# Will this change to a Trainium2 kernel pass its check?

The kernel runs 3 model parts in a row (vith, minicpm2, bitnet) on the 8 cores of one Trainium2 chip. It is written with Tile and Bass and kept as a source tree under src/, which a build step joins into one file. The check builds it, runs it in the instruction-level simulator with the race detector on, and compares the outputs with a reference. The source before the change passes.

## The change

~~~diff
--- a/src/bitnet/norm.py
+++ b/src/bitnet/norm.py
@@ -18,6 +18,6 @@
     hT = k.kept["b.h1T"] = k.sbuf("b.h1T", [128, KT, BATCH])
     yield from rows.turned_norm(k, ("b.ss", "b.hn"), x[:BATCH, :], k.packed["bitnet_g_a"], hT)
     xres = k.kept["b.xres"] = k.sbuf("b.xres", [128, QC])
-    pid = nc.sync.partition_id()
-    nc.sync.dma_start(out=xres[:BATCH, :], in_=x[:BATCH, bass.ds(pid * QC, QC)])
+    pid = nc.scalar.partition_id()
+    nc.scalar.dma_start(out=xres[:BATCH, :], in_=x[:BATCH, bass.ds(pid * QC, QC)])
 
--- a/src/common/down.py
+++ b/src/common/down.py
@@ -1,21 +1,18 @@
 from src.common import transpose
 from src.common.kit import ALU
-from src.common.layer import SHARE, WIDE
 from src.common.weave import Wait
 from src.common.weave_cost import BIG, LANDED, pe
 CHUNKS = ((0, 512), (512, 1024), (1024, 1536))
 def scatter_shares(k, c, g, hid, w):
-    got = k.kept[f"{c.tag}.got{g.tag}"] = k.traffic.receive(g.tag, [[128, 8, SHARE]] * g.n)
+    got = k.kept[f"{c.tag}.got{g.tag}"] = k.traffic.receive(g.tag, [[128, 8, c.e]] * g.n)
     for n, i in enumerate(g.tiles):
-        part = k.sbuf(f"{c.tag}.part{i}", [128, WIDE])
+        part = k.sbuf(f"{c.tag}.part{i}", [128, c.d])
         for b, (lo, hi) in enumerate(CHUNKS):
             hi = min(hi, c.d)
             ps = k.bank(g, [128, hi - lo])
             for m in range(c.tiles):
                 k.nc.tensor.matmul(ps[:], hid[: c.rows, m, 128 * n : 128 * n + 128], w[: c.rows, m, lo:hi], start=m == 0, stop=m == c.tiles - 1)
             transpose.copy(k, "act" if b == 1 else "dve", part[:, lo:hi], ps[:])
-            if b == 0 and c.d < WIDE:
-                transpose.copy(k, "dve", part[:, c.d :], part[:, : WIDE - c.d])
             yield pe(c.tiles, hi - lo)
         x = k.traffic.piece([got[n]])
         x.scatter(got[n][:], part[:], "R (S u) (o f) -> S (o u) R f", o=8)
@@ -23,13 +20,13 @@
     yield Wait(LANDED if g.n == 1 else BIG)
 def sum_shares(k, c, g, x1):
     nc, got = k.nc, k.kept[f"{c.tag}.got{g.tag}"]
-    y = k.kept[f"{c.tag}.y{g.tag}"] = k.sbuf(f"{c.tag}.y{g.tag}", [128, g.n, SHARE])
+    y = k.kept[f"{c.tag}.y{g.tag}"] = k.sbuf(f"{c.tag}.y{g.tag}", [128, g.n, c.e])
     for t in range(g.n):
-        ps = k.bank(g, [128, SHARE])
+        ps = k.bank(g, [128, c.e])
         for r in range(8):
             nc.tensor.matmul(ps[:], k.ident[:], got[t][:, r, :], start=r == 0, stop=r == 7)
         nc.vector.scalar_tensor_tensor(out=y[:, t, :], in0=ps[:], scalar=c.branch, in1=x1[:, t, :], op0=ALU.mult, op1=ALU.add)
-        yield pe(8, SHARE)
+        yield pe(8, c.e)
 def deliver(k, c, g, out):
     whole = k.traffic.whole[c.tag]
     y, lo = k.kept[f"{c.tag}.y{g.tag}"], 128 * g.first
@@ -38,6 +35,6 @@
     for t in range(g.n):
         x.gather(rows[128 * t : 128 * t + 128, :], y[:, t, :], "R (o u) f -> S (R u) (o f)", o=8)
     x.arrive()
-    k.nc.sync.dma_start(out=out[lo : lo + g.tokens, :], in_=rows[:, : c.d])
+    k.nc.sync.dma_start(out=out[lo : lo + g.tokens, :], in_=rows)
     yield 0.0
 
--- a/src/common/exchange.py
+++ b/src/common/exchange.py
@@ -3,7 +3,7 @@
 SEMAPHORES = 30
 SLOTS = {"f": (7680, 6144), "b": (9216, 9216)}
 HELD = {"x": 5120}
-WHOLE = {"v": (512, 1536), "m": (512, 1536)}
+WHOLE = {"v": (512, 1280), "m": (512, 1536)}
 _BYTES = {**{f"{c}{n}": size for c, sizes in SLOTS.items() for n, size in enumerate(sizes)}, **HELD}
 REGIONS = [(f"x.{name}", size, ("end",)) for name, size in _BYTES.items()]
 class Traffic:
--- a/src/common/layer.py
+++ b/src/common/layer.py
@@ -1,6 +1,4 @@
 from dataclasses import dataclass
-WIDE = 1536
-SHARE = WIDE // 8
 @dataclass(frozen=True)
 class Prompt:
     tag: str
--- /dev/null
+++ b/src/common/widen.py
@@ -0,0 +1,34 @@
+from src.common.kit import ALU
+def pieces(narrow, wide):
+    e, w, f, out = narrow // 8, wide // 8, 0, []
+    while f < wide:
+        (to, at), (from_, col) = divmod(f, w), divmod(f % narrow, e)
+        n = min(w - at, e - col)
+        out.append((to, at, from_, col, n))
+        f += n
+    return out
+def groups(narrow, wide):
+    found = {}
+    for to, at, from_, col, n in pieces(narrow, wide):
+        found.setdefault((at, col, n), []).append((to, from_))
+    e, w = narrow // 8, wide // 8
+    cover = [(0, 0, e), (e, 0, w - e)]
+    order = [g for g in cover if g in found] + sorted(g for g in found if g not in cover)
+    assert order[:2] == cover
+    return [(*g, found[g]) for g in order]
+def prepare(k, region, narrow, wide):
+    table = groups(narrow, wide)
+    t = k.sbuf(region, [128, len(table), 128])
+    k.nc.gpsimd.memset(t[:], 0.0)
+    for g, (_, _, _, moves) in enumerate(table):
+        for to, from_ in moves:
+            d = t[:, g, 16 * to : 16 * to + 16]
+            k.nc.gpsimd.affine_select(out=d, in_=d, pattern=[[-1, 16]], compare_op=ALU.not_equal, fill=1.0, base=-16 * from_, channel_multiplier=1)
+    return t, table
+def widen(k, g, moved, rows, out):
+    t, table = moved
+    ps = k.bank(g, [128, out.shape[-1]])
+    for n, (at, col, count, _) in enumerate(table):
+        k.nc.tensor.matmul(ps[:, at : at + count], t[:, n, :], rows[:, col : col + count], start=n == 0, stop=n == len(table) - 1, skip_group_check=True)
+    k.nc.scalar.copy(out=out, in_=ps[:])
+
--- a/src/minicpm2/enter.py
+++ b/src/minicpm2/enter.py
@@ -1,12 +1,16 @@
-from src.common import down, norms, owner
+from src.common import down, norms, owner, widen
 from src.common.weave import Wait
 from src.common.weave_cost import OUT
 from src.minicpm2.config import CFG, D
 from src.vith.config import CFG as VITH
 def run(k, g):
     owner.blank_mix(k, CFG, g)
-    yield from down.sum_shares(k, VITH, g, k.kept[f"v.x1e{g.tag}"])
+    yield from down.sum_shares(k, VITH, g, k.kept[f"v.x1d{g.tag}"])
+    x = k.kept[f"m.x{g.tag}"] = k.sbuf(f"m.x{g.tag}", [128, g.n, CFG.e])
+    for t in range(g.n):
+        widen.widen(k, g, k.kept["widen"], k.kept[f"v.y{g.tag}"][:, t, :], x[:, t, :])
+        yield 0.6
     yield Wait(OUT)
-    h = yield from norms.own_rms(k, CFG, g, "m.n1", k.kept[f"v.y{g.tag}"], k.own["minicpm2_g_a"], D)
+    h = yield from norms.own_rms(k, CFG, g, "m.n1", x, k.own["minicpm2_g_a"], D)
     owner.gather_turned(k, CFG, g, "h1", h)
 
--- a/src/minicpm2/mid.py
+++ b/src/minicpm2/mid.py
@@ -6,7 +6,7 @@
     yield from k.stream.need("m.wo")
     yield Wait(LANDED)
     mz = owner.turned_mix(k, CFG, g)
-    yield from owner.output_product(k, CFG, g, mz, k.kept["m.wo"], k.kept[f"v.y{g.tag}"])
+    yield from owner.output_product(k, CFG, g, mz, k.kept["m.wo"], k.kept[f"m.x{g.tag}"])
     x1 = k.kept[f"m.x1{g.tag}"]
     yield Wait(OUT)
     h = yield from norms.own_rms(k, CFG, g, "m.n2", x1, k.own["minicpm2_g_m"], D)
--- a/src/minicpm2/plan.py
+++ b/src/minicpm2/plan.py
@@ -1,5 +1,4 @@
 from src.common.group import BULK, FAST
-from src.common.layer import SHARE, WIDE
 from src.minicpm2.config import COLS, D, KT, MINE, MT, WIDTH
 E = D // 8
 BOTH = lambda s: (f"{s}.f", f"{s}.b")
@@ -7,7 +6,7 @@
     t, n = g.tag, g.n
     enter, qkv, att, mid, mlp = ((f"m.{s}.{t}",) for s in ("in", "qkv", "att", "mid", "mlp"))
     return [
-        (f"m.n1s{t}", 2 * n * 4, enter), (f"m.n1j{t}", E * 4, enter), (f"m.n1h{t}", n * E * 2, enter),
+        (f"m.x{t}", n * E * 2, mid), (f"m.n1s{t}", 2 * n * 4, enter), (f"m.n1j{t}", E * 4, enter), (f"m.n1h{t}", n * E * 2, enter),
         (f"m.h1T{t}", KT * n * 32, qkv), (f"m.h1g{t}", 8 * KT * n * 32, qkv),
         *[(f"m.{s}{j}{t}", n * b, qkv) for s, b in (("raw", 256), ("ra", 512), ("rb", 512)) for j in range(2)], (f"m.vT{t}", n * 256, qkv),
         (f"m.negmax{t}", n * MINE * 2, att), (f"m.rs{t}", MINE * 4, att), *[(f"m.p{j}{t}", 4 * MINE * 256, att) for j in range(2)],
@@ -16,8 +15,8 @@
         (f"m.n2s{t}", 2 * n * 4, mid), (f"m.n2j{t}", E * 4, mid), (f"m.n2h{t}", n * E * 2, mid),
         (f"m.h2T{t}", KT * n * 32, mlp), (f"m.h2g{t}", 8 * KT * n * 32, mlp),
         *[(f"m.silu{j}{t}", n * 512, mlp) for j in range(2)], (f"m.hid{t}", MT * n * 256, mlp),
-        *[(f"m.part{i}", WIDE * 2, mlp) for i in g.tiles], *[(f"m.got{i}", 8 * SHARE * 2, mlp) for i in g.tiles],
-        (f"m.y{t}", n * SHARE * 2, (f"out.m{t}", "b.norm") if t == "f" else (f"out.m{t}",)),
+        *[(f"m.part{i}", D * 2, mlp) for i in g.tiles],
+        (f"m.y{t}", n * E * 2, (f"out.m{t}", "b.norm") if t == "f" else (f"out.m{t}",)),
     ]
 REGIONS = [
     *[(f"m.w{n}", KT * c * 2, BOTH("m.qkv")) for n, c in (("q", COLS), ("k", WIDTH), ("v", WIDTH))],
--- a/src/schedule.py
+++ b/src/schedule.py
@@ -7,7 +7,7 @@
 from src.bitnet import plan as b_plan
 from src.bitnet import qkv as b_qkv
 from src.bitnet import weights as b_weights
-from src.common import consts, down, exchange, owner
+from src.common import consts, down, exchange, owner, widen
 from src.common.group import BULK, FAST
 from src.common.weave import weave
 from src.minicpm2 import attention as m_attention
@@ -32,7 +32,7 @@
 PACKED = b_config.PACKED
 OWN_BYTES = 2 * sum(n // 8 for _, n in OWN_ROWS)
 ALWAYS = [("c.ident", 256), ("c.ident32", 512), ("c.ones", 256), ("c.cols", 512), ("c.eps", 32), ("c.masks", 512), ("c.swap", 256),
-          ("c.unit", 512), ("c.own", OWN_BYTES), ("c.packed", 4 * sum(n // 128 for _, n in PACKED))]
+          ("c.unit", 512), ("c.own", OWN_BYTES), ("c.widen", 10 * 256), ("c.packed", 4 * sum(n // 128 for _, n in PACKED))]
 LONG = ["b.turn", "m.turn", "m.q", "m.k", "m.v", "v.mzf", "v.mzb", "v.xresf", "v.xresb", "v.qk", "v.v"]
 FIRST = [("c.cols16", 256), ("c.eighths", OWN_BYTES), ("c.spread", 256), ("c.packed16", 2 * sum(n // 128 for _, n in PACKED))]
 REGIONS = [*[(n, b, ("end",)) for n, b in ALWAYS], *[(n, b, ("prepare",)) for n, b in FIRST], *v_plan.REGIONS, *m_plan.REGIONS, *b_plan.REGIONS, *exchange.REGIONS]
@@ -48,6 +48,7 @@
     for g in (FAST, BULK):
         owner.blank_mix(k, v_config.CFG, g)
     m_qkv.prepare(k)
+    k.kept["widen"] = widen.prepare(k, "c.widen", v_config.D, m_config.D)
     v_start.run(k)
     k.kept["prepare"] = own, columns
 def _prepare(k):
--- a/src/vith/mid.py
+++ b/src/vith/mid.py
@@ -1,6 +1,5 @@
 from src.common import norms, owner
 from src.common.kit import ALU, F32
-from src.common.layer import SHARE, WIDE
 from src.common.weave import Wait
 from src.common.weave_cost import LANDED, OUT
 from src.vith.config import CFG, D
@@ -15,18 +14,6 @@
     yield Wait(OUT)
     h = yield from norms.own_layer_norm(k, CFG, g, "v.n2", x1, sums[:], k.own["vith_g_m"], k.own["vith_b_m"], D)
     owner.gather_turned(k, CFG, g, "h2", h)
-    x1d = k.sbuf(f"v.x1d{g.tag}", [128, g.n, e], F32)
+    x1d = k.kept[f"v.x1d{g.tag}"] = k.sbuf(f"v.x1d{g.tag}", [128, g.n, e], F32)
     nc.vector.tensor_tensor(out=x1d[:], in0=x1[:], in1=k.own["vith_b_down"].unsqueeze(1).to_broadcast([128, g.n, e]), op=ALU.add)
-    x1e = k.kept[f"v.x1e{g.tag}"] = k.sbuf(f"v.x1e{g.tag}", [128, g.n, SHARE], F32)
-    rows = lambda o: slice(16 * o, 16 * o + 16)
-    k.stream.send([x1e, x1d], [(x1e[rows(to), :, at : at + n], x1d[rows(from_), :, col : col + n]) for to, at, from_, col, n in pieces()], ahead=16)
-def pieces():
-    out, e, f = [], D // 8, 0
-    while f < WIDE:
-        to, at = divmod(f, SHARE)
-        from_, col = divmod(f % D, e)
-        n = min(SHARE - at, e - col)
-        out.append((to, at, from_, col, n))
-        f += n
-    return out
 
--- a/src/vith/plan.py
+++ b/src/vith/plan.py
@@ -1,20 +1,19 @@
 from src.common.group import BULK, FAST
-from src.common.layer import SHARE, WIDE
 from src.vith.config import COLS, D, KT, MINE, MT, WIDTH
 E = D // 8
 BOTH = lambda s: (f"{s}.f", f"{s}.b")
 def _group(g):
     t, n = g.tag, g.n
-    att, mid, mlp, end = ((f"{s}.{t}",) for s in ("v.att", "v.mid", "v.mlp", "m.mid"))
+    att, mid, mlp = ((f"{s}.{t}",) for s in ("v.att", "v.mid", "v.mlp"))
     return [
         (f"v.p0{t}", n * 1024, att), (f"v.p1{t}", n * 1024, att), (f"v.negmax{t}", n * MINE * 2, att), (f"v.rs{t}", MINE * 4, att),
         (f"v.mix{t}", n * COLS * 2, mid), (f"v.mixg{t}", n * E * 2, mid), (f"v.mz{t}", n * KT * 96, mid),
         (f"v.x1{t}", n * E * 4, mid), (f"v.sum{t}", n * 4, mid), (f"v.xres{t}", n * E * 4, mid),
         (f"v.n2s{t}", 3 * n * 4, mid), (f"v.n2j{t}", E * 4, mid), (f"v.n2h{t}", n * E * 2, mid),
-        (f"v.x1d{t}", n * E * 4, mlp), (f"v.x1e{t}", n * SHARE * 4, mlp),
+        (f"v.x1d{t}", n * E * 4, (f"m.in.{t}",)),
         (f"v.h2T{t}", KT * n * 32, mlp), (f"v.h2g{t}", 8 * KT * n * 32, mlp), (f"v.hid{t}", MT * n * 256, mlp),
-        *[(f"v.part{i}", WIDE * 2, mlp) for i in g.tiles], *[(f"v.got{i}", 8 * SHARE * 2, mlp) for i in g.tiles],
-        (f"v.y{t}", n * SHARE * 2, (*end, f"out.v{t}")),
+        *[(f"v.part{i}", D * 2, mlp) for i in g.tiles],
+        (f"v.y{t}", n * E * 2, (f"m.in.{t}", f"out.v{t}")),
     ]
 REGIONS = [
     *[(f"v.xt{i}", 2 * D, ("start",)) for i in range(4)], *[(f"v.hn{i}", 2 * D, ("start",)) for i in range(4)],
~~~

## Review

The change replaces the DMA-built x1e tile with a matmul-based widening, drops the part and got padding, and moves the bitnet residual load to the scalar queue. Which files does src/ hold, so that the memory placement can be found?

~~~text
$ wc -l src/*
    1 src/NAME
   83 src/bitnet/attention.py
   22 src/bitnet/cache.py
   18 src/bitnet/config.py
   44 src/bitnet/mlp.py
   22 src/bitnet/norm.py
   30 src/bitnet/oproj.py
   17 src/bitnet/plan.py
   23 src/bitnet/qkv.py
   29 src/bitnet/rows.py
    7 src/bitnet/weights.py
  206 src/build.py
   47 src/common/arena.py
   76 src/common/consts.py
   42 src/common/down.py
   42 src/common/exchange.py
   21 src/common/group.py
   15 src/common/kit.py
   19 src/common/layer.py
   49 src/common/norms.py
   43 src/common/owner.py
   13 src/common/softmax.py
   77 src/common/stream.py
    9 src/common/transpose.py
   35 src/common/weave.py
    5 src/common/weave_cost.py
   12 src/main.py
   38 src/minicpm2/attention.py
   16 src/minicpm2/config.py
   11 src/minicpm2/enter.py
   13 src/minicpm2/mid.py
   29 src/minicpm2/mlp.py
   29 src/minicpm2/plan.py
   50 src/minicpm2/qkv.py
   18 src/minicpm2/rotation.py
    7 src/minicpm2/weights.py
   94 src/schedule.py
   41 src/vith/attention.py
   19 src/vith/config.py
   31 src/vith/mid.py
   21 src/vith/mlp.py
   21 src/vith/norm.py
   29 src/vith/plan.py
   29 src/vith/qkv.py
   66 src/vith/start.py
   23 src/vith/weights.py
 1592 total
~~~

The list shows src/schedule.py at 94 lines, which the change edits. What order of steps does it give, and what does the region table feed?

~~~text
$ cat -n src/schedule.py | sed -n '1,80p'
1	from src.bitnet import attention as b_attention
2	from src.bitnet import cache as b_cache
3	from src.bitnet import config as b_config
4	from src.bitnet import mlp as b_mlp
5	from src.bitnet import norm as b_norm
6	from src.bitnet import oproj as b_oproj
7	from src.bitnet import plan as b_plan
8	from src.bitnet import qkv as b_qkv
9	from src.bitnet import weights as b_weights
10	from src.common import consts, down, exchange, owner
11	from src.common.group import BULK, FAST
12	from src.common.weave import weave
13	from src.minicpm2 import attention as m_attention
14	from src.minicpm2 import config as m_config
15	from src.minicpm2 import enter as m_enter
16	from src.minicpm2 import mid as m_mid
17	from src.minicpm2 import mlp as m_mlp
18	from src.minicpm2 import plan as m_plan
19	from src.minicpm2 import qkv as m_qkv
20	from src.minicpm2 import rotation as m_rotation
21	from src.minicpm2 import weights as m_weights
22	from src.vith import attention as v_attention
23	from src.vith import config as v_config
24	from src.vith import mid as v_mid
25	from src.vith import mlp as v_mlp
26	from src.vith import plan as v_plan
27	from src.vith import start as v_start
28	from src.vith import weights as v_weights
29	SHARDS = {**v_config.SHARDS, **m_config.SHARDS, **b_config.SHARDS}
30	COLUMNS = [*v_config.COLUMNS, *b_config.COLUMNS]
31	OWN_ROWS = [*v_config.OWN_ROWS, *m_config.OWN_ROWS]
32	PACKED = b_config.PACKED
33	OWN_BYTES = 2 * sum(n // 8 for _, n in OWN_ROWS)
34	ALWAYS = [("c.ident", 256), ("c.ident32", 512), ("c.ones", 256), ("c.cols", 512), ("c.eps", 32), ("c.masks", 512), ("c.swap", 256),
35	          ("c.unit", 512), ("c.own", OWN_BYTES), ("c.packed", 4 * sum(n // 128 for _, n in PACKED))]
36	LONG = ["b.turn", "m.turn", "m.q", "m.k", "m.v", "v.mzf", "v.mzb", "v.xresf", "v.xresb", "v.qk", "v.v"]
37	FIRST = [("c.cols16", 256), ("c.eighths", OWN_BYTES), ("c.spread", 256), ("c.packed16", 2 * sum(n // 128 for _, n in PACKED))]
38	REGIONS = [*[(n, b, ("end",)) for n, b in ALWAYS], *[(n, b, ("prepare",)) for n, b in FIRST], *v_plan.REGIONS, *m_plan.REGIONS, *b_plan.REGIONS, *exchange.REGIONS]
39	def _start(k):
40	    k.packed = {}
41	    v_start.load(k)
42	    consts.make(k)
43	    own = consts.load_own_rows(k, OWN_ROWS)
44	    v_weights.load_residual(k)
45	    columns = consts.load_columns(k, "c.cols", COLUMNS, k.nc.gpsimd)
46	    m_rotation.load(k)
47	    k.packed.update(consts.packed_columns(k, "c.packed", PACKED, k.nc.gpsimd))
48	    for g in (FAST, BULK):
49	        owner.blank_mix(k, v_config.CFG, g)
50	    m_qkv.prepare(k)
51	    v_start.run(k)
52	    k.kept["prepare"] = own, columns
53	def _prepare(k):
54	    own, columns = k.kept["prepare"]
55	    k.own = consts.own_rows(k, BULK, OWN_ROWS, own)
56	    v_weights.residual(k)
57	    k.cols = consts.columns(k, "c.cols", BULK, *columns)
58	    yield 0.5
59	    b_cache.rotation(k)
60	    m_rotation.prepare(k)
61	    yield 1.0
62	F, B = (FAST,), (BULK,)
63	LEAD = [
64	    ("v.att.f", v_attention.run, F), ("v.mid.f", v_mid.run, F), ("v.mlp.f", v_mlp.run, F),
65	    ("m.in.f", m_enter.run, F), ("m.qkv.f", m_qkv.run, F), ("m.att.f", m_attention.run, F), ("m.mid.f", m_mid.run, F), ("m.mlp.f", m_mlp.run, F),
66	    ("b.norm", b_norm.run, ()), ("b.qkv", b_qkv.run, ()), ("b.attn", b_attention.run, ()), ("b.oproj", b_oproj.run, ()),
67	    ("b.up", b_mlp.up, ()), ("b.down", b_mlp.down, ()),
68	]
69	FILL = [
70	    ("prepare", _prepare, ()), ("v.att.b", v_attention.run, B), ("v.mid.b", v_mid.run, B),
71	    ("v.mlp.b", v_mlp.run, B), ("m.in.b", m_enter.run, B),
72	    ("out.vf", down.deliver, None), ("out.vb", down.deliver, None),
73	    ("b.keys", b_cache.turn, ()), ("m.qkv.b", m_qkv.run, B), ("m.att.b", m_attention.run, B),
74	    ("m.mid.b", m_mid.run, B), ("m.mlp.b", m_mlp.run, B), ("m.out.b", m_mlp.out, B),
75	    ("out.mf", down.deliver, None), ("out.mb", down.deliver, None),
76	]
77	LOADS = [*v_weights.LOADS, *m_weights.LOADS, *b_weights.LOADS]
78	OUT = {"out.vf": (v_config.CFG, FAST, 0), "out.vb": (v_config.CFG, BULK, 0), "out.mf": (m_config.CFG, FAST, 1), "out.mb": (m_config.CFG, BULK, 1)}
79	def _made(k, stage, function, args):
80	    if args is None:
~~~

The list shows src/common/arena.py at 47 lines. How does it place regions in SBUF, and until which step does each one live?

~~~text
$ cat -n src/common/arena.py | sed -n '1,47p'
1	from concourse import mybir
2	USABLE = 206 * 1024
3	BANK = 2048
4	class Arena:
5	    def __init__(self, pool, regions):
6	        self.pool, self.count, self.peak = pool, 0, 0
7	        self.live = {}
8	        self.size = {name: (size + 31) // 32 * 32 for name, size, _ in regions}
9	        self.open = {name: {*last} for name, _, last in regions}
10	        assert len(self.size) == len(regions), "a region is listed twice"
11	    def _place(self, size, top):
12	        taken = sorted(self.live.values())
13	        gaps, at = [], 0
14	        for o, n in [*taken, (USABLE, 0)]:
15	            if o - at >= size:
16	                gaps.append((at, o))
17	            at = max(at, o + n)
18	        assert gaps, f"no room for {size} bytes in {sorted((o, n, r) for r, (o, n) in self.live.items())}"
19	        return gaps[-1][1] - size if top else gaps[0][0]
20	    def fits(self, region, spare):
21	        free = USABLE - sum(n for _, n in self.live.values())
22	        taken = [0, *(o + n for o, n in sorted(self.live.values()))], [*(o for o, _ in sorted(self.live.values())), USABLE]
23	        return free >= self.size[region] + spare and max(b - a for a, b in zip(*taken)) >= self.size[region]
24	    def reserve(self, regions):
25	        for r in regions:
26	            self.live[r] = (self._place(self.size[r], False), self.size[r])
27	    def tile(self, region, shape, dtype, top=False):
28	        need = 2 if dtype == mybir.dt.bfloat16 else 4
29	        for n in shape[1:]:
30	            need *= n
31	        assert need <= self.size[region], f"{region}: {need} bytes in {self.size[region]}"
32	        if region not in self.live:
33	            self.live[region] = (self._place(self.size[region], top), self.size[region])
34	            self.peak = max(self.peak, sum(n for _, n in self.live.values()))
35	        self.count += 1
36	        return self.pool.tile([128, *shape[1:]], dtype, name=f"{region.replace('.', '_')}_{self.count}", offset=self.live[region][0])
37	    def over(self, stage):
38	        for region in [r for r in self.live if stage in self.open[r]]:
39	            self.open[region].discard(stage)
40	            if not self.open[region]:
41	                del self.live[region]
42	class Banks:
43	    def __init__(self, pool):
44	        self.pool, self.count = pool, 0
45	    def tile(self, bank, shape, dtype):
46	        self.count += 1
47	        return self.pool.tile(shape, dtype, name=f"bank{bank}_{self.count}", offset=bank * BANK)
~~~

arena.py lines 11 to 41 place a region in the first gap that is large enough, or with top at the upper end of the last such gap, with an assertion, and a region dies when all its listed stages are over; schedule.py printed to line 80. Named hazards: SBUF room or stage lifetimes, PSUM columns not started, and the scalar queue blocking. How do lines 79 to 94 drive the arena and stages?

~~~text
$ cat -n src/schedule.py | sed -n '79,94p'
79	def _made(k, stage, function, args):
80	    if args is None:
81	        c, g, n = OUT[stage]
82	        return stage, lambda: function(k, c, g, k.outs[n])
83	    return stage, lambda: function(k, *args)
84	def run(k):
85	    log = []
86	    def over(stage):
87	        k.arena.over(stage)
88	        k.stream.pump()
89	    k.arena.reserve([n for n, *_ in (*exchange.REGIONS, *ALWAYS)] + LONG)
90	    with k.tc.manual_schedule(), exchange.traffic(k):
91	        _start(k)
92	        over("start")
93	        weave([[_made(k, *s) for s in LEAD], [_made(k, *s) for s in FILL]], over, log)
94	    return log
~~~

The earlier list names src/common/stream.py, whose send the old v.x1e path used. What does the stream do with queued sends, room for loads and the fits test of arena.py?

~~~text
$ cat -n src/common/stream.py | sed -n '1,77p'
1	from src.common.weave import Wait
2	RING = 20
3	PART = 330_000
4	AHEAD = 3
5	SPARE = 36 * 1024
6	class Load:
7	    def __init__(self, region, kind, *args, **more):
8	        self.region, self.kind, self.args, self.more = region, kind, args, more
9	class Stream:
10	    def __init__(self, k, loads):
11	        self.k, self.count, self.pending = k, 0, list(loads)
12	        self.ring = [k.tc.alloc_semaphore(f"load{n}") for n in range(RING)]
13	    def pump(self):
14	        while self.pending and self.k.arena.fits(self.pending[0].region, SPARE):
15	            x = self.pending.pop(0)
16	            self.k.kept[x.region] = getattr(self, x.kind)(x.region, *x.args, **x.more)
17	    def need(self, *regions):
18	        while any(r not in self.k.kept for r in regions):
19	            yield Wait(0.5)
20	    def send(self, tiles, copies, ahead=AHEAD):
21	        sp, marks = self.k.nc.sync, []
22	        for _ in copies:
23	            marks.append(self.ring[self.count % RING])
24	            self.count += 1
25	        done = {(sem, 16 * marks.count(sem)): tiles for sem in marks}
26	        with self.k.tc.tile_critical(name=f"load_{self.count}", done=done):
27	            for n, (out, in_) in enumerate(copies):
28	                if n >= ahead:
29	                    sp.wait_ge(marks[n - ahead], 16)
30	                sp.dma_start(out=out, in_=in_).then_inc(marks[n], 16)
31	            if len(copies) >= AHEAD and ahead == AHEAD:
32	                sp.wait_ge(marks[-AHEAD], 16)
33	    def by_core(self, region, name, rows, tiles):
34	        w = self.k.ins[name]
35	        t = self._tile(region, [rows, 8 * tiles, w.shape[1]])
36	        src = w[:, :].rearrange("(r p m) c -> p r m c", p=rows, m=tiles)
37	        self.send([t], [(t[:rows, tiles * r : tiles * r + tiles, :], src[:, r, :, :]) for r in range(8)])
38	        return t
39	    def keys(self, region, name):
40	        return self._cache(region, self.k.ins[name][:, :, :, :].rearrange("j h s e -> (j h s) e").rearrange("(p n) e -> p n e", p=128))
41	    def values(self, region, name):
42	        return self._cache(region, self.k.ins[name][:, :, :, :].rearrange("j h s e -> s (j h) e"))
43	    def _cache(self, region, src):
44	        t = self._tile(region, list(src.shape))
45	        self.send([t], self._by_tiles(t, 128, t[:], src))
46	        return t
47	    def _tile(self, region, shape):
48	        return self.k.arena.tile(region, shape, self.k.bf16, top=True)
49	    def _by_tiles(self, t, rows, out, in_):
50	        n, tiles = max(1, PART // (2 * rows * out.shape[2])), out.shape[1]
51	        cuts = [(a, min(a + n, tiles)) for a in range(0, tiles, n)]
52	        return [(out[:, a:b, :], in_[:, a:b, :]) for a, b in cuts]
53	    def natural(self, region, names, rows=128):
54	        from_ = [self.k.ins[n] for n in names]
55	        tiles, widths = from_[0].shape[0] // rows, [w.shape[1] for w in from_]
56	        t, at, copies = self._tile(region, [rows, tiles, sum(widths)]), 0, []
57	        for w, n in zip(from_, widths):
58	            copies += self._by_tiles(t, rows, t[:rows, :, at : at + n], w[:, :].rearrange("(t p) c -> p t c", p=rows))
59	            at += n
60	        self.send([t], copies)
61	        return t
62	    def packed(self, region, name):
63	        w = self.k.ins[name]
64	        t = self._tile(region, [128, w.shape[0] // 128, w.shape[1]])
65	        self.send([t], self._by_tiles(t, 128, t[:], w[:, :].rearrange("(p t) c -> p t c", p=128)))
66	        return t
67	    def grouped(self, region, name):
68	        w = self.k.ins[name]
69	        d, n = w.shape
70	        nb = d // 256
71	        t, copies = self._tile(region, [128, 2 * nb, n]), []
72	        for l in range(2):
73	            for j in range(4):
74	                src = w[d // 8 * (2 * j + l) : d // 8 * (2 * j + l + 1), :].rearrange("(e b) c -> e b c", b=nb)
75	                copies += self._by_tiles(t, 32, t[32 * j : 32 * j + 32, nb * l : nb * l + nb, :], src)
76	        self.send([t], copies)
77	        return t
~~~

stream.py lines 20 to 32 give sends a ring of 20 semaphores with waits at 16. schedule.py names src/bitnet/norm.py, whose residual load moves to the scalar queue. Where does the source x come from, and what orders the load of b.xres against its writer?

~~~text
$ cat -n src/bitnet/norm.py | sed -n '1,22p'
1	import concourse.bass as bass
2	from src.bitnet import rows
3	from src.bitnet.config import BATCH, D, KT, QC, X1
4	from src.common import down
5	from src.common.group import FAST
6	from src.common.weave import Wait
7	from src.common.weave_cost import LANDED
8	from src.minicpm2.config import CFG as MINICPM
9	def run(k):
10	    nc, x = k.nc, k.traffic.slots["x"]
11	    yield from down.sum_shares(k, MINICPM, FAST, k.kept["m.x1f"])
12	    k.traffic.receive("f", [])
13	    e = k.traffic.piece([x[:, :X1]])
14	    e.gather(x[:, :X1], k.kept["m.yf"][:, 0, :], "R (o u) f -> S (R u) (o f)", o=8)
15	    e.arrive()
16	    yield Wait(LANDED)
17	    nc.vector.tensor_copy(out=x[:BATCH, X1:], in_=x[:BATCH, : D - X1])
18	    hT = k.kept["b.h1T"] = k.sbuf("b.h1T", [128, KT, BATCH])
19	    yield from rows.turned_norm(k, ("b.ss", "b.hn"), x[:BATCH, :], k.packed["bitnet_g_a"], hT)
20	    xres = k.kept["b.xres"] = k.sbuf("b.xres", [128, QC])
21	    pid = nc.sync.partition_id()
22	    nc.sync.dma_start(out=xres[:BATCH, :], in_=x[:BATCH, bass.ds(pid * QC, QC)])
~~~

widen.py starts one column range of its bank and writes the others with start False. What do docs/ say about start flags, accumulation groups and what a matmul without start does to columns not yet written, and about tile_critical's done counts?

~~~text
$ grep -rnE 'start=|start flag|accumulat|skip_group|pending|tile_critical|partition_id' docs
(library or docs, not printed)
~~~

norm.py line 21 takes partition_id on sync and docs/trainium-docs/engines/06-advanced-details.md lines 153 to 159 describe overwrite or accumulate by a written bit. Which bits does start clear, per the PSUM page?

~~~text
$ grep -rnE has_written docs/trainium-docs/memories
(library or docs, not printed)
~~~

The PSUM page lines 105 to 135 say start clears written bits over a whole bank times quadrants, so the ordered cover of widen.py likely overwrites before it adds. Remote slots matter next, in src/common/owner.py: which residual tile does output_product read, and what data order do the slots rest on?

~~~text
$ cat -n src/common/owner.py | sed -n '1,43p'
1	from src.common.kit import ALU, F32
2	from src.common.weave_cost import pe
3	def blank_mix(k, c, g):
4	    t = k.kept[f"{c.tag}.mz{g.tag}"] = k.sbuf(f"{c.tag}.mz{g.tag}", [128, c.kt, g.n, 48])
5	    k.nc.gpsimd.memset(t[:], 0.0)
6	def turn(k, c, out, rows):
7	    k.nc.vector.transpose(out=out.rearrange("p (l b) u -> p b l u", l=2), in_=rows.rearrange("p (e b) -> p b e", b=c.nb))
8	def send_mix(k, c, g, mix):
9	    [mixg] = k.traffic.receive(g.tag, [[128, g.n, c.e]])
10	    k.kept[f"{c.tag}.mixg{g.tag}"] = mixg
11	    x = k.traffic.piece([mixg])
12	    x.scatter(mixg[:], mix[:], "R (S u) i f -> S (R u) i f")
13	    x.arrive()
14	def turned_mix(k, c, g):
15	    mz, mixg = k.kept[f"{c.tag}.mz{g.tag}"], k.kept[f"{c.tag}.mixg{g.tag}"]
16	    for t in range(g.n):
17	        turn(k, c, mz[:, :, t, 16:32], mixg[:, t, :])
18	    return mz
19	def output_product(k, c, g, mz, w, residual, sums=None):
20	    nc = k.nc
21	    x1 = k.kept[f"{c.tag}.x1{g.tag}"] = k.sbuf(f"{c.tag}.x1{g.tag}", [128, g.n, c.e], F32)
22	    for t in range(g.n):
23	        ps = k.bank(g, [128, c.e])
24	        for f in range(c.kt):
25	            for half in range(2):
26	                for j in range(4):
27	                    at = c.e * (2 * j + half)
28	                    first, last = f == half == 0, f == c.kt - 1 and half == 1
29	                    nc.tensor.matmul(ps[32 * j : 32 * j + 32, :], mz[:, f, t, 16 - 16 * half : 48 - 16 * half], w[:, f, at : at + c.e], start=first, stop=last)
30	        kw = {} if sums is None else {"accum_out": sums[:, t : t + 1]}
31	        nc.vector.scalar_tensor_tensor(out=x1[:, t, :], in0=ps[:], scalar=c.branch, in1=residual[:, t, :], op0=ALU.mult, op1=ALU.add, **kw)
32	        yield pe(8 * c.kt, 40)
33	def gather_turned(k, c, g, name, h):
34	    hT = k.sbuf(f"{c.tag}.{name}T{g.tag}", [128, c.kt, g.n, 16])
35	    for t in range(g.n):
36	        turn(k, c, hT[:, :, t, :], h[:, t, :])
37	    [out] = k.traffic.receive(g.tag, [[128, 8, c.kt * g.own]])
38	    k.kept[f"{c.tag}.{name}g{g.tag}"] = out
39	    x = k.traffic.piece([out])
40	    x.gather(out[:], hT[:].rearrange("p f i u -> p (f i u)"), "R p c -> S p R c")
41	    x.arrive()
42	def tokens(g, gathered, f):
43	    return gathered[:, :, g.own * f : g.own * f + g.own]
~~~

owner.py lines 9 to 13 scatter rows of c.e on the same verbs. What are the widths of both models, the e property, and the sign used by other affine_select calls?

~~~text
$ grep -rnE 'affine_select|^[A-Z, ]*\bD\b.* = |CFG = |def e\b|def own_rms|d // 8|tc\.tile_pool|Arena\(|in0=x|skip_group|LOADS = |Load\("|scalar\.copy|def copy' src
src/main.py:10:        k = Kit(tc, ins, outs, Arena(sbuf, schedule.REGIONS), Banks(psum))
src/minicpm2/config.py:2:D, HEADS, WIDTH, HIDDEN = 1536, 24, 64, 3840
src/minicpm2/config.py:9:CFG = Prompt("m", D, ROWS, MT, BRANCH)
src/minicpm2/weights.py:3:LOADS = [
src/minicpm2/weights.py:4:    *[Load(f"m.w{n}", "grouped", f"minicpm2_w_{n}") for n in "qkv"], Load("m.wo", "grouped", "minicpm2_w_o"),
src/minicpm2/weights.py:5:    Load("m.wg", "grouped", "minicpm2_w_gate"), Load("m.wu", "grouped", "minicpm2_w_up"),
src/minicpm2/weights.py:6:    Load("m.wdown", "natural", ["minicpm2_w_down"], rows=ROWS),
src/minicpm2/qkv.py:18:    nc.scalar.copy(out=_by_tiles(g, raw[:], True), in_=_by_tiles(g, ps[:]))
src/minicpm2/qkv.py:47:    nc.scalar.copy(out=_by_tiles(g, vT[:WIDTH, :], True), in_=_by_tiles(g, ps[:WIDTH, :]))
src/schedule.py:77:LOADS = [*v_weights.LOADS, *m_weights.LOADS, *b_weights.LOADS]
src/common/transpose.py:8:def copy(k, engine, out, in_):
src/common/transpose.py:9:    k.nc.scalar.copy(out=out, in_=in_) if engine == "act" else k.nc.vector.tensor_copy(out=out, in_=in_)
src/common/layer.py:15:    def e(self):
src/common/layer.py:16:        return self.d // 8
src/common/stream.py:74:                src = w[d // 8 * (2 * j + l) : d // 8 * (2 * j + l + 1), :].rearrange("(e b) c -> e b c", b=nb)
src/common/consts.py:19:        nc.gpsimd.affine_select(out=k.masks[:, j, :], in_=k.masks[:, j, :], pattern=[[-sign, 128]], compare_op=ALU.is_ge, fill=MASKED, base=0, channel_multiplier=sign)
src/common/consts.py:66:        nc.scalar.copy(out=out[:, first : first + n], in_=ps[:])
src/common/softmax.py:9:    k.nc.scalar.copy(out=out, in_=ps[at : at + 1, :, :])
src/common/norms.py:17:def own_rms(k, c, g, name, x, gain, d):
src/common/norms.py:29:        nc.vector.scalar_tensor_tensor(out=h[:, t, :], in0=x[:, t, :], scalar=r[:, t : t + 1], in1=gain, op0=ALU.mult, op1=ALU.mult)
src/common/norms.py:47:        nc.vector.scalar_tensor_tensor(out=junk[:], in0=x[:, t, :], scalar=minus[:, t : t + 1], in1=gain, op0=ALU.add, op1=ALU.mult)
src/vith/norm.py:16:        nc.vector.tensor_scalar(out=hn[:], in0=x_t[:], scalar1=mean, scalar2=rstd, op0=ALU.subtract, op1=ALU.mult)
src/vith/config.py:2:D, HEADS, WIDTH, HIDDEN = 1280, 16, 80, 5120
src/vith/config.py:9:CFG = Prompt("v", D, 128, MT, 1.0)
src/vith/start.py:21:    nc.vector.tensor_scalar(out=hn[:], in0=x[:], scalar1=mv[:, 0:1], scalar2=mv[:, 1:2], op0=ALU.subtract, op1=ALU.mult)
src/vith/start.py:47:    nc.scalar.copy(out=tok[:].rearrange("p h e -> p (h e)"), in_=both[:].rearrange("p a c -> p (a c)"))
src/vith/mid.py:19:    nc.vector.tensor_tensor(out=x1d[:], in0=x1[:], in1=k.own["vith_b_down"].unsqueeze(1).to_broadcast([128, g.n, e]), op=ALU.add)
src/vith/weights.py:6:LOADS = [
src/vith/weights.py:7:    *[Load(f"v.w{n}", "packed", f"vith_w_{n}") for n in "qkv"], Load("v.wo", "grouped", "vith_w_o"),
src/vith/weights.py:8:    Load("v.wup", "grouped", "vith_w_up"), Load("v.wdown", "natural", ["vith_w_down"]),
src/bitnet/config.py:1:D, KT, BATCH, MINE = 2560, 20, 96, 12
src/bitnet/rows.py:14:    nc.vector.tensor_tensor_reduce(out=h[:BATCH, hi], in0=x[:, hi], in1=x[:, hi], scale=1.0, scalar=0.0, op0=ALU.mult, op1=ALU.add, accum_out=t[:BATCH, 1:2])
src/bitnet/rows.py:18:    nc.vector.tensor_scalar(out=h[:BATCH, lo], in0=x[:, lo], scalar1=r, scalar2=None, op0=ALU.mult)
src/bitnet/attention.py:23:    nc.scalar.copy(out=kr[:].rearrange("p h j -> p (h j)"), in_=ps[:, NQ:])
src/bitnet/weights.py:3:LOADS = [
src/bitnet/weights.py:4:    Load("b.kn", "keys", "bitnet_k_past"), *[Load(f"b.w{n}", "packed", f"bitnet_w_{n}") for n in "qkv"],
src/bitnet/weights.py:5:    Load("b.v", "values", "bitnet_v_past"), Load("b.wo", "natural", ["bitnet_w_o"]),
src/bitnet/weights.py:6:    Load("b.wg", "packed", "bitnet_w_gate"), Load("b.wu", "packed", "bitnet_w_up"), Load("b.wd", "by_core", "bitnet_w_down", ROWS, 4),
src/bitnet/oproj.py:15:    nc.scalar.copy(out=dst[:, :, half:, :], in_=src[:, :, half:, :])
src/bitnet/oproj.py:23:    nc.scalar.copy(out=x1h[:BATCH, :], in_=x1[:BATCH, :])
~~~

stream.py lines 25 to 32 name ring semaphores in done, and the removal of two sends of x1e pieces shifts which semaphore each later load takes. What do the Tile pages in docs/ say about clearing and reusing semaphores between such sections?

~~~text
$ grep -rnE '`?done=|local_sem|clears? (the|its|each) semaphore|source of (a|the) (send|remote)|reads? its source' docs/trainium-docs/programming-models/02-tile.md
(library or docs, not printed)
~~~

The greps gave D 1280 and 1536 and e as d//8; they pointed to 02-tile.md line 147, where done counts run from the section's entry. How does Tile keep a section's waits from earlier increments on a shared ring semaphore, now that two sends of 16 copies vanish?

~~~text
$ cat -n docs/trainium-docs/programming-models/02-tile.md | sed -n '116,164p'
(library or docs, not printed)
~~~

The 02-tile.md lines answered the last question: Tile counts a listed semaphore on across sections until the context closes, offsets the body's waits by the entry count, and lets an increment happen only after the section before has reached its count. What does the check return for the changed kernel, with SBUF packing and the simulator's start flag not fully worked through?

## Verdict

1. Pieces of 1280 columns (share 160) replace 1536 (share 192); ten constant bf16 matrices then widen v.y into m.x. Walking pieces(1280, 1536) gives 16 moves in 10 distinct groups, and c.widen holds 10 times 256 bytes.
2. PSUM: the first matmul starts columns 0 to 160, the second writes 160 to 192. The PSUM page says start clears written bits over the whole bank in the 32-partition quadrants that the matmul writes, here all four, so the second overwrites and the rest add. The simulator's own code was not seen; likely the same.
3. Lifetimes: v.x1d and v.y now last until m.in (v.y also until out.v), m.x until m.mid, matching enter.py and mid.py.
4. Room: arena.py checks gaps and stream.py keeps 36 KB spare. The 2560 reserved bytes count in fits; m.x replaces the old length of v.y. Not fully packed by hand, so open, likely safe.
5. Ring: two sends of 16 copies vanish. 02-tile.md line 157 makes Tile offset waits and hold increments on shared semaphores, so this is closed.
6. Remote slots: owner.py already scatters rows of c.e; the chain got, y, m.x, norm, gather keeps its data order.
7. b.xres on the scalar queue reads x after the vector copy of norm.py line 17.
8. Values: a selection of bf16 values, some of them taken twice, through these 0/1 matrices is exact.

Forecast: passes.

## The check

~~~text
tile_stack_vith_minicpm2_bitnet.py: 43 modules, 1398 lines
Relative error of output 0 in the simulator: 3.725e-03
Relative error of output 1 in the simulator: 4.157e-03
Relative error of output 2 in the simulator: 7.280e-03
1 passed
~~~

## What the pass rests on

The check passed, with output errors from 3.725e-03 to 7.280e-03. widen.py gives only its first matmul a start flag, and the new m.x and outputs 1 and 2 rest on the ten products adding up in one bank. What exactly does a second start in the same bank clear, per 02-psum.md?

~~~text
$ cat -n docs/trainium-docs/memories/02-psum.md | sed -n '103,145p'
(library or docs, not printed)
~~~

src/ now holds the changed kernel, in which widen.py lies. Which line of it carries the start flag, so that a single whole-line replacement can be made, and which lines produce the table order?

~~~text
$ grep -rnE 'start=|cover|order' src/common/widen.py
15:    cover = [(0, 0, e), (e, 0, w - e)]
16:    order = [g for g in cover if g in found] + sorted(g for g in found if g not in cover)
17:    assert order[:2] == cover
18:    return [(*g, found[g]) for g in order]
32:        k.nc.tensor.matmul(ps[:, at : at + count], t[:, n, :], rows[:, col : col + count], start=n == 0, stop=n == len(table) - 1, skip_group_check=True)
~~~

02-psum.md lines 126 to 129 showed that a start clears the written bits of the whole bank in the 32-partition quadrants that the matmul writes, and leaves the bytes that it does not write, and widen.py line 32 sets start on the first of ten products; does a second start on columns 160 to 192 lose what the first product wrote in columns 0 to 160?

In src/common/widen.py line 32 the first of the ten products alone carries start, so the second overwrites columns 160 to 192 and the eight later ones add. A start on the second product, which writes columns 160 to 192, also clears the written bits of columns 0 to 160. The third product then overwrites columns 0 to 128, with zeros in rows 0 to 15 and 80 to 95, and a later one does so in 128 to 160. The first product is lost and the check should report wrong values.

~~~diff
--- a/src/common/widen.py
+++ b/src/common/widen.py
@@ -29,6 +29,6 @@
     t, table = moved
     ps = k.bank(g, [128, out.shape[-1]])
     for n, (at, col, count, _) in enumerate(table):
-        k.nc.tensor.matmul(ps[:, at : at + count], t[:, n, :], rows[:, col : col + count], start=n == 0, stop=n == len(table) - 1, skip_group_check=True)
+        k.nc.tensor.matmul(ps[:, at : at + count], t[:, n, :], rows[:, col : col + count], start=n < 2, stop=n == len(table) - 1, skip_group_check=True)
     k.nc.scalar.copy(out=out, in_=ps[:])
 
~~~

Wrong values: the build and the run finish with no race, output 0 stays near 3.725e-03, and output 1, likely also output 2, fails the comparison with a large relative error and no NaN.

~~~text
tile_stack_vith_minicpm2_bitnet.py: 43 modules, 1398 lines
Relative error of output 0 in the simulator: 3.725e-03
Relative error of output 1 in the simulator: 4.627e-01
Relative error of output 2 in the simulator: 6.154e-01
E   AssertionError: relative error 4.626638e-01 > 2e-2 in output 1
E   assert 0.4626638090085485 < 0.02
1 failed
~~~

## Why

In src/common/widen.py ten matmuls build each tile's slice of m.x in one PSUM bank, and only the first carries start. By docs/trainium-docs/memories/02-psum.md, on TRN2 a matmul with start clears the written bits of the whole bank in the 32-partition quadrants it writes; one without start overwrites where a bit is clear and adds where it is set. The changed kernel passed. With start also on the second product, by that rule later products overwrite the first: output 0 kept 3.725e-03, output 1 failed at 4.627e-01 and output 2 showed 6.154e-01. The runs do not isolate the new lifetimes, the room for c.widen or the queue of b.xres. In down.py, and in widen.py as it passed, each accumulation carried start on its first product alone; in widen.py start on the second product too failed.

Read before the verdict: src/schedule.py:1-80, src/common/arena.py:1-47, src/schedule.py:79-94, src/common/stream.py:1-77, src/bitnet/norm.py:1-22, src/common/owner.py:1-43, docs/trainium-docs/programming-models/02-tile.md:116-164.
